# Will this change to a Trainium2 kernel pass its check?

The kernel runs 3 model parts in a row (eva02, sana, gemma270) on the 8 cores of one Trainium2 chip. It is written with Tile and Bass and kept as a source tree under src/, which a build step joins into one file. The check builds it, runs it in the instruction-level simulator with the race detector on, and compares the outputs with a reference. The source before the change passes.

## The change

~~~diff
--- a/src/common/consts.py
+++ b/src/common/consts.py
@@ -18,6 +18,7 @@
     for name, n, dtype in (("ones", 128, BF16), ("ones32", 128, FP32), ("zero", 8, FP32), ("minus_half", 16, FP32), ("spare", 8, FP32)):
         c[name] = shelf.put(name, [128, n], dtype)
     c["hot"] = shelf.put("hot", [128, 4, 128], BF16)
+    c["spare_row"] = c["hot"].rearrange("p a b -> p (a b)")
 def load(m, lane):
     table = m.nc.inline_tensor(np.concatenate([np.eye(128, dtype=np.float32), swap_matrix()], axis=1), name="eye_swap")
     m.preload("Exp")
@@ -78,8 +79,7 @@
             whole = source.shape[0] // 128
             batch.add(lane, self.raw[at : at + whole, :], source[0 : whole * 128].rearrange("(n p) -> n p", p=128))
             if whole < n:
-                rest = source[whole * 128 :]
-                batch.add(lane, self.raw[at + whole : at + n, 0 : rest.shape[0]], rest.unsqueeze(0))
+                batch.add(lane, self.raw[at + whole : at + n, :], source[-128 + source.shape[0] :].unsqueeze(0))
         self.loaded = batch.all
     def turn(self, bank):
         m = self.m
--- a/src/common/norm.py
+++ b/src/common/norm.py
@@ -1,7 +1,6 @@
 from concourse import mybir
 from src.common.arena import FP32
 OP = mybir.AluOpType
-ACT = mybir.ActivationFunctionType
 def rsqrt(m, out, var, eps, after):
     m.dve.wait(after)
     m.pool.wait(m.dve.mark(m.nc.vector.tensor_scalar(out, var, eps, None, OP.add)), m.const["ones_at"])
@@ -13,23 +12,16 @@
         self.stats = shelf.put(f"{name}_stats", [128, pieces, 6], FP32)
         self.mv = shelf.put(f"{name}_mv", [128, 2], FP32)
         self.rstd = shelf.put(f"{name}_rstd", [128, 1], FP32)
-        self.nmr = shelf.put(f"{name}_nmr", [128, 1], FP32)
     def piece(self, i, view, *after):
         self.m.dve.wait(*after)
         self.last = self.m.dve.mark(self.m.nc.vector.bn_stats(self.stats[:, i, :], view))
         return self.last
-    def close(self, eps, for_act=True):
+    def close(self, eps):
         m, v = self.m, self.m.nc.vector
         m.dve.wait(self.last)
-        flat = self.stats.rearrange("p a b -> p (a b)")
-        self.ready = rsqrt(m, self.rstd, self.mv[:, 1:2], eps, m.dve.mark(v.bn_aggr(self.mv, flat)))
-        m.dve.wait(self.ready)
-        if for_act:
-            self.ready_act = m.dve.mark(v.tensor_scalar(self.nmr, self.mv[:, 0:1], self.rstd, -1.0, OP.mult, OP.mult))
-    def rows_dve(self, out, in_):
+        self.joined = m.dve.mark(v.bn_aggr(self.mv, self.stats.rearrange("p a b -> p (a b)")))
+        self.ready = rsqrt(m, self.rstd, self.mv[:, 1:2], eps, self.joined)
+    def rows(self, out, in_):
         self.m.dve.wait(self.ready)
         return self.m.dve.mark(self.m.nc.vector.tensor_scalar(out, in_, self.mv[:, 0:1], self.rstd, OP.subtract, OP.mult))
-    def rows_act(self, out, in_):
-        self.m.act.wait(self.ready_act)
-        return self.m.act.mark(self.m.nc.scalar.activation(out, in_, ACT.Identity, bias=self.nmr, scale=self.rstd))
 
--- a/src/common/stream.py
+++ b/src/common/stream.py
@@ -32,6 +32,11 @@
         load = self.by_name[name]
         self.m.pe.wait(load.ready)
         return self.view(load, part)
+    def use_all(self, name, n):
+        load = self.by_name[name]
+        self.m.pe.wait(load.ready)
+        tiles = sum(shape[1] for _, shape, _ in load.parts)
+        return self.slots[load.slot][:, 0 : tiles * n].rearrange("p (k n) -> p k n", n=n)
     def done(self, name, mark):
         self.by_name[name].freed = mark
     def hold(self, name, *marks):
--- a/src/common/turn.py
+++ b/src/common/turn.py
@@ -12,8 +12,8 @@
 def out_scaled(m, lane, bank, pieces, after):
     lane.wait(after)
     marks = []
-    for at, dst, scale, bias in pieces:
-        src = m.psum.half_words(bank)[0 : dst.shape[0], at : at + dst.shape[1]]
+    for at, dst, scale, bias, *rows in pieces:
+        src = m.psum.half_words(bank)[rows[0] if rows else slice(0, 128), at : at + dst.shape[1]]
         if lane is m.act:
             inst = m.nc.scalar.activation(dst, src, ACT.Identity, bias=bias, scale=scale)
         else:
@@ -27,17 +27,14 @@
     mark = lane.mark(inst)
     m.bank_free(mark, bank)
     return mark
-def own_tokens(m, z, z_marks, out, tiles, banks, scale, bias):
-    marks = [None] * tiles
-    for base in range(0, tiles, 8):
-        for half, lane in ((0, m.act), (1, m.dve)):
-            mine = [k for k in range(base + half, min(base + 8, tiles), 2)]
-            if not mine:
-                continue
-            bank = banks[(base // 8 * 2 + half) % len(banks)]
-            done = blocks(m, bank, [z[:, k * 128 : (k + 1) * 128] for k in mine], [z_marks(k) for k in mine])
-            pieces = [(i * 128, out[:, k, :], scale(k), bias(k)) for i, k in enumerate(mine)]
-            for k, mark in zip(mine, out_scaled(m, lane, bank, pieces, done)):
-                marks[k] = mark
-    return marks
+def normalized(m, moments, x, z, out, pieces, scale, bias, again=()):
+    marks = {}
+    for ks, bank, lane in pieces:
+        cols = slice(ks[0] * 128, ks[-1] * 128 + 128)
+        done = moments.rows(z[:, cols], x[:, cols])
+        turned = blocks(m, bank, [z[:, k * 128 : (k + 1) * 128] for k in ks], [done])
+        places = [(i, k) for i, k in enumerate(ks)] + [(ks.index(b), k) for b, k in again if b in ks]
+        got = out_scaled(m, lane, bank, [(i * 128, out[:, k, :], scale(k), bias(k)) for i, k in places], turned)
+        marks |= {k: mark for (_, k), mark in zip(places, got)}
+    return [marks[k] for k in sorted(marks)]
 
--- /dev/null
+++ b/src/common/warm.py
@@ -0,0 +1,7 @@
+def keep(m, bank, count, *after):
+    m.pe.wait(*after)
+    m.bank_wait(bank)
+    for _ in range(count):
+        inst = m.nc.tensor.matmul(m.psum.bank(bank), m.const["eye"], m.const["spare_row"], start=True, stop=True)
+    m.bank_free(m.pe.mark(inst), bank)
+
--- a/src/eva02/attend.py
+++ b/src/eva02/attend.py
@@ -60,17 +60,17 @@
         peaks.find(m, L, 0, tile, 2 * (tile % 3))
         if tile == 4:
             peaks.to_row(m, L, 0, 0, 6)
-    peaks.find(m, L, 1, 0, 4)
+    peaks.find(m, L, 1, 0, 4, False)
     peaks.to_row(m, L, 0, 1, 7)
     after_rows()
     scores(m, L, 0)
     scores(m, L, 1)
-    peaks.find(m, L, 1, 1, 6)
+    peaks.find(m, L, 1, 1, 6, False)
     for step in range(16):
         values(m, L, step)
         if step < 6:
             scores(m, L, step + 2)
-            peaks.find(m, L, 1, step + 2, 6)
+            peaks.find(m, L, 1, step + 2, 6, False)
         elif step == 6:
             peaks.to_row(m, L, 1, 0, 6)
             peaks.to_row(m, L, 1, 1, 7)
--- a/src/eva02/config.py
+++ b/src/eva02/config.py
@@ -6,6 +6,6 @@
 CHUNK = 448
 HID_CHUNKS = HID // CHUNK
 HID_KT = -(-HID // 128)
-LAST = HID - 128 * (HID_KT - 1)
+OLD = 128 * HID_KT - HID
 SCORE_SCALE = 0.125
 
--- a/src/eva02/ffn.py
+++ b/src/eva02/ffn.py
@@ -33,21 +33,17 @@
     m.dve.wait(last)
     L.half_at = getattr(L, "half_at", []) + [m.dve.mark(m.nc.vector.bn_aggr(L.half[:, g, :], L.stats[g].rearrange("p a b -> p (a b)")))]
     L.peer_half_at = getattr(L, "peer_half_at", []) + [m.exchange.to_peer(f"half{g}", L.half_peer[1 - g], L.half[:, g, :], [L.half_at[g]])]
-def down(m, L, rows, g, base, between=lambda i: None):
-    marks = [None, None]
-    for i in range(4):
-        last = i == 3
-        ks = (9, 10) if last else range(3 * i, 3 * i + 3)
-        parts = [m.stream.use(f"e_down{i}", p) for p in range(2 if last else 1)]
-        rhs = (lambda k, cols: parts[k - 9][:, cols]) if last else (lambda k, cols: parts[0][:, k - 3 * i, cols])
-        lhs = lambda k: L.zhT[0 : (C.LAST if k == 10 else 128), g, k, :]
-        for half in range(2):
-            cols = slice(half * 512, half * 512 + 512)
-            bias = rows.row("eva02_b_down", half * 512, half * 512 + 512) if last and g == 0 else None
-            marks[half] = dense.group(m, base + half, 512, lhs, lambda k: rhs(k, cols), ks, bias, lambda k: L.zhT_at[g][k], i == 0, last)
-        if g == 0:
-            m.stream.done(f"e_down{i}", marks[1])
-        between(i)
+def down(m, L, rows, g, base, between=lambda half: None):
+    marks = []
+    views = [m.stream.use_all(f"e_down{i}", C.D) for i in range(4)]
+    for half in range(2):
+        cols = slice(half * 512, half * 512 + 512)
+        bias = rows.row("eva02_b_down", half * 512, half * 512 + 512) if g == 0 else None
+        rhs = lambda k: views[k // 3][:, k % 3, cols]
+        marks.append(dense.group(m, base + half, 512, lambda k: L.zhT[:, g, k, :], rhs, range(C.HID_KT), bias, lambda k: L.zhT_at[g][k]))
+        between(half)
+    for i in range(4 if g == 0 else 0):
+        m.stream.done(f"e_down{i}", marks[1])
     return marks
 def send_part(m, L, marks, base):
     sent = []
--- a/src/eva02/hidden.py
+++ b/src/eva02/hidden.py
@@ -24,14 +24,14 @@
         L.zh_at[g].append(m.dve.mark(inst))
 def turned(m, L, g, cols, banks, lanes):
     L.zhT_at[g] = [None] * C.HID_KT
+    spans = [(k * 128, k * 128 + 128) for k in range(C.HID_KT - 1)] + [(C.HID - 128, C.HID)]
     for i, (bank, lane) in enumerate(zip(banks, lanes)):
         ks = range(4 * i, min(4 * i + 4, C.HID_KT))
-        blocks = [L.zh[:, g, k * 128 : min((k + 1) * 128, C.HID)] for k in ks]
-        done = turn.blocks(m, bank, blocks, [L.zh_at[g][min((ks[-1] * 128 + 127) // C.CHUNK, C.HID_CHUNKS - 1)]])
+        done = turn.blocks(m, bank, [L.zh[:, g, a:b] for a, b in spans[ks[0] : ks[-1] + 1]], [L.zh_at[g][(spans[ks[-1]][1] - 1) // C.CHUNK]])
         pieces = []
         for j, k in enumerate(ks):
-            n = blocks[j].shape[1]
-            pieces.append((j * 128, L.zhT[0:n, g, k, :], cols.col("eva02_g_hid", k)[0:n, :], cols.col("eva02_b_hid", k)[0:n, :]))
+            rows = slice(C.OLD if k == C.HID_KT - 1 else 0, 128)
+            pieces.append((j * 128, L.zhT[rows, g, k, :], cols.col("eva02_g_hid", k)[rows, :], cols.col("eva02_b_hid", k)[rows, :], rows))
         for k, mark in zip(ks, turn.out_scaled(m, lane, bank, pieces, done)):
             L.zhT_at[g][k] = mark
 
--- a/src/eva02/layer.py
+++ b/src/eva02/layer.py
@@ -1,3 +1,5 @@
+from src.common import warm
+from src.eva02 import config as C
 from src.eva02 import attend, ffn, hidden, norm_in, project, qkv, rope, tokens
 def fill(m, L):
     g, pool = m.nc.gpsimd, m.pool
@@ -8,6 +10,9 @@
             pool.wait(pool.mark(g.memset(L.arm[n][other, h, :], value)))
     L.arm_filled = pool.so_far
     L.va_ones = pool.mark(g.memset(L.va, 1.0))
+def clear_old(m, L):
+    for g in range(2):
+        m.dve.mark(m.nc.vector.memset(L.zhT[0 : C.OLD, g, C.HID_KT - 1, :], 0.0))
 def begin(m, L):
     L.rstd_at, L.z_at, L.turned, L.hT_at = {}, {}, {}, {0: [], 1: []}
     L.raw_at, L.products_at, L.turn_free, L.turns, L.arm_at, L.row_at, L.peak_at, L.mix_at = {}, {}, [None, None], 0, {}, {}, {}, {}
@@ -44,15 +49,17 @@
     rope.combine(m, L, "q", 1)
     qkv.keep_v(m, L, 1)
 def rest(m, L, cols, rows, with_half):
+    clear_old(m, L)
     marks = project.project(m, L, rows)
     project.residual(m, L, marks)
     project.turn_own(m, L, cols)
     ffn.gate_up(m, L, rows)
     L.zh_at, L.zhT_at = {}, {}
     hidden.normalize(m, L, 1)
+    warm.keep(m, 3, 8, L.half_at[1])
     hidden.turned(m, L, 1, cols, (4, 5, 6), (m.act, m.dve, m.act))
     hidden.normalize(m, L, 0)
-    own_turned = lambda i: i == 1 and hidden.turned(m, L, 0, cols, (7, 4, 5), (m.act, m.dve, m.act))
+    own_turned = lambda half: half == 0 and hidden.turned(m, L, 0, cols, (7, 4, 5), (m.act, m.dve, m.act))
     marks = ffn.down(m, L, rows, 1, 0, own_turned)
     ffn.send_part(m, L, marks, 0)
     m.stream.hold("s_o0", L.part_at)
--- a/src/eva02/peaks.py
+++ b/src/eva02/peaks.py
@@ -1,22 +1,26 @@
 from concourse import mybir
 OP = mybir.AluOpType
 ROW = (64, 0)
-def find(m, L, h, tile, pair):
-    q, k = L.arm["q"], L.arm["k"]
+def find(m, L, h, tile, pair, whole=True):
+    q, k, v = L.arm["q"], L.arm["k"], m.nc.vector
+    done = []
     for half in range(2):
         m.pe.wait(L.arm_at["q", tile // 4], L.arm_at["k", half])
         m.bank_wait(pair + half)
         rhs = k[:, h, half * 512 : half * 512 + 512]
-        inst = m.nc.tensor.matmul(m.psum.bank(pair + half), q[:, h, tile * 128 : (tile + 1) * 128], rhs, start=True, stop=True)
-    m.dve.wait(m.pe.mark(inst))
-    both = m.psum.banks(pair, 2).rearrange("p a b -> p (a b)")
-    mark = L.peak_at[h, tile] = m.dve.mark(m.nc.vector.tensor_reduce(L.peak[:, h, tile : tile + 1], both, mybir.AxisListType.X, OP.max))
-    m.bank_free(mark, pair, pair + 1)
+        done.append(m.pe.mark(m.nc.tensor.matmul(m.psum.bank(pair + half), q[:, h, tile * 128 : (tile + 1) * 128], rhs, start=True, stop=True)))
+    for half in range(1 if whole else 2):
+        m.dve.wait(done[1] if whole else done[half])
+        src = m.psum.banks(pair, 2).rearrange("p a b -> p (a b)") if whole else m.psum.bank(pair + half)
+        mark = m.dve.mark(v.tensor_reduce(L.peak[:, h, tile, half : half + 1], src, mybir.AxisListType.X, OP.max))
+        m.bank_free(mark, *((pair, pair + 1) if whole else (pair + half,)))
+    L.peak_at[h, tile] = mark
 def to_row(m, L, h, half, bank):
     tiles = range(half * 4, half * 4 + 4)
     four = slice(half * 4, half * 4 + 4)
-    m.pool.wait(L.peak_at[h, tiles[-1]])
-    m.pe.wait(m.pool.mark(m.nc.gpsimd.tensor_copy(L.peak16[:, h, four], L.peak[:, h, four])))
+    m.dve.wait(L.peak_at[h, tiles[-1]])
+    first, second = L.peak[:, h, four, 0], L.peak[:, h, four, h]
+    m.pe.wait(m.dve.mark(m.nc.vector.tensor_tensor(L.peak16[:, h, four], first, second, OP.max)))
     m.bank_wait(bank)
     row = slice(ROW[h], ROW[h] + 1)
     for i, t in enumerate(tiles):
--- a/src/eva02/plan.py
+++ b/src/eva02/plan.py
@@ -15,7 +15,7 @@
         self.arm = {"q": w.put("qa", [128, 2, C.TOKENS], BF16), "k": w.put("ka", [128, 2, C.TOKENS], BF16)}
         self.va = w.put("va", [128, 8, 2, 66], BF16)
         self.p = w.put("p", [128, 3, C.TOKENS], BF16)
-        self.peak = w.put("peak", [128, 2, 8], FP32)
+        self.peak = w.put("peak", [128, 2, 8, 2], FP32)
         self.peak16 = w.put("peak16", [128, 2, 8], BF16)
         self.over = w.put("over", [128, 2, 8], FP32)
         self.mix = w.put("mix", [128, 8, 128], BF16)
@@ -55,7 +55,7 @@
             out.append(Load(f"e_{n}{c}", [(0, [128, C.KT, C.CHUNK], ktiles(w[n], c * C.CHUNK, (c + 1) * C.CHUNK))]))
     for i in range(3):
         out.append(Load(f"e_down{i}", [(0, [128, 3, C.D], ktiles(w["down"][i * 384 : (i + 1) * 384, :], 0, C.D))]))
-    tail = [(0, [128, C.D], w["down"][1152:1280, :]), (C.D, [C.LAST, C.D], w["down"][1280:1344, :])]
+    tail = [(0, [128, 1, C.D], ktiles(w["down"][1152:1280, :], 0, C.D)), (C.D, [128, 1, C.D], ktiles(w["down"][C.HID - 128 :, :], 0, C.D))]
     out.append(Load("e_down3", tail))
     return out
 
--- a/src/eva02/project.py
+++ b/src/eva02/project.py
@@ -1,21 +1,18 @@
 from concourse import mybir
-from src.common import dense, turn
+from src.common import dense, turn, warm
 from src.common.norm import Moments
 from src.eva02 import config as C
 OP = mybir.AluOpType
 def trade(m, L):
     L.recv_at = m.exchange.spread("mix", L.recv, L.mixT, L.mixT_at, rearrange="R p (S t) -> S p R t")
 def project(m, L, rows):
-    marks = [None, None]
+    marks = []
+    views = [m.stream.use(f"e_o{i}") for i in range(3)]
+    for half in range(2):
+        cols = slice(half * 512, half * 512 + 512)
+        bias = rows.row("eva02_b_o", half * 512, half * 512 + 512)
+        marks.append(dense.group(m, half, 512, lambda k: L.recv[:, k, :], lambda k: views[k // 3][:, k % 3, cols], range(8), bias, lambda k: L.recv_at))
     for i in range(3):
-        w = m.stream.use(f"e_o{i}")
-        ks = range(i * 3, min(i * 3 + 3, 8))
-        for half in range(2):
-            cols = slice(half * 512, half * 512 + 512)
-            bias = rows.row("eva02_b_o", half * 512, half * 512 + 512) if i == 2 else None
-            marks[half] = dense.group(
-                m, half, 512, lambda k: L.recv[:, k, :], lambda k: w[:, k - i * 3, cols], ks, bias, lambda k: L.recv_at, i == 0, i == 2
-            )
         m.stream.done(f"e_o{i}", marks[1])
     return marks
 def residual(m, L, marks):
@@ -27,14 +24,14 @@
         done = m.dve.mark(m.nc.vector.tensor_tensor(L.x1[:, cols], m.psum.bank(half), L.own[:, cols], OP.add))
         m.bank_free(done, half)
         L.mo.piece(half, L.x1[:, cols], done)
+        warm.keep(m, 7, 4, marks[half], done)
     L.mo.close(C.EPS)
-    L.z_own = [L.mo.rows_dve(L.z[:, 0:512], L.x1[:, 0:512]), L.mo.rows_act(L.z[:, 512:1024], L.x1[:, 512:1024])]
+    warm.keep(m, 7, 4, L.mo.joined)
 def turn_own(m, L, cols):
     m.act.wait(cols.ready)
     m.dve.wait(cols.ready)
-    own = turn.own_tokens(
-        m, L.z, lambda k: L.z_own[k // 4], L.zT[0], C.KT, (2, 3), lambda k: cols.col("eva02_g_m", k), lambda k: cols.col("eva02_b_m", k)
-    )
-    peer = m.exchange.to_peer("zT", L.zT[1], L.zT[0], own[-2:])
+    pieces = [((0, 1, 2, 3), 2, m.act), ((4, 5, 6, 7), 3, m.dve)]
+    own = turn.normalized(m, L.mo, L.x1, L.z, L.zT[0], pieces, lambda k: cols.col("eva02_g_m", k), lambda k: cols.col("eva02_b_m", k))
+    peer = m.exchange.to_peer("zT", L.zT[1], L.zT[0], [own[3], own[7]])
     L.zT_at = [own, [peer] * C.KT]
 
--- a/src/gemma270/layer.py
+++ b/src/gemma270/layer.py
@@ -1,9 +1,8 @@
 from src.gemma270 import attend, ffn, project, qkv
-def attention(m, L, y1_at, meanwhile):
+def attention(m, L, y1_at):
     qkv.tokens(m, L, y1_at)
     qkv.project(m, L)
     qkv.heads(m, L)
-    meanwhile()
     attend.scores(m, L)
     attend.softmax(m, L)
     attend.values(m, L)
--- a/src/sana/config.py
+++ b/src/sana/config.py
@@ -5,7 +5,7 @@
 CHUNKS = D // CHUNK
 UP = [(a, min(a + CHUNK, HID)) for a in range(0, HID, CHUNK)]
 HID_KT = -(-HID // 128)
-LAST = HID - 128 * (HID_KT - 1)
+OLD = 128 * HID_KT - HID
 WITH_SUM = HEAD + 1
 GROUPS = HEADS // 4
 STATE = GROUPS * WITH_SUM
--- a/src/sana/ffn.py
+++ b/src/sana/ffn.py
@@ -3,38 +3,40 @@
 from src.sana import config as C
 OP = mybir.AluOpType
 ACT = mybir.ActivationFunctionType
+def clear_old(m, L):
+    for g in range(2):
+        m.dve.mark(m.nc.vector.memset(L.hidT[0 : C.OLD, g, C.HID_KT - 1, :], 0.0))
 def up(m, L, cols):
     L.hidT_at = [[None] * C.HID_KT for _ in range(2)]
     for g, tokens in enumerate((L.hT, L.hT_peer)):
         for c, (a, b) in enumerate(C.UP):
             w = m.stream.use(f"s_up{c}")
             bank = (4 * g + c) % 4
-            tiles = [slice(x, min(x + 128, b - a)) for x in range(0, b - a, 128)]
+            tiles = [slice(x, x + 128) for x in range(0, b - a - 127, 128)]
+            if tiles[-1].stop < b - a:
+                tiles.append(slice(b - a - 128, b - a))
             ready = lambda k: L.h2T_at[k] if g == 0 else L.peer_at
             done = dense.turned(m, bank, lambda k, t: w[:, k, t], lambda k: tokens[:, k, :], tiles, range(C.KT), ready)
             if g == 1:
                 m.stream.done(f"s_up{c}", done)
             m.act.wait(done, cols.ready)
-            for i, t in enumerate(tiles):
-                k, n = a // 128 + i, t.stop - t.start
-                src = m.psum.bank(bank)[0:n, i * 128 : (i + 1) * 128]
-                bias = cols.col("sana_b_mup", k)[0:n, :]
-                L.hidT_at[g][k] = m.act.mark(m.nc.scalar.activation(L.hidT[0:n, g, k, :], src, ACT.Gelu_apprx_tanh, bias=bias, scale=1.0))
+            for i in range(len(tiles)):
+                k = a // 128 + i
+                rows = slice(C.OLD if k == C.HID_KT - 1 else 0, 128)
+                src = m.psum.bank(bank)[rows, i * 128 : (i + 1) * 128]
+                bias = cols.col("sana_b_mup", k)[rows, :]
+                L.hidT_at[g][k] = m.act.mark(m.nc.scalar.activation(L.hidT[rows, g, k, :], src, ACT.Gelu_apprx_tanh, bias=bias, scale=1.0))
             m.bank_free(L.hidT_at[g][k], bank)
 def down(m, L, rows, g, base):
-    marks = [None] * 3
-    for i in range(4):
-        last = i == 3
-        parts = [m.stream.use(f"s_down{i}", p) for p in range(2 if last else 1)]
-        ks = (9, 10, 11) if last else range(3 * i, 3 * i + 3)
-        lhs = lambda k: L.hidT[0 : (C.LAST if k == 11 else 128), g, k, :]
-        for c in range(3):
-            cols = slice(c * C.CHUNK, (c + 1) * C.CHUNK)
-            bias = rows.row("sana_b_mdown", c * C.CHUNK, (c + 1) * C.CHUNK) if last and g == 0 else None
-            rhs = lambda k: parts[1][:, cols] if k == 11 else parts[0][:, k - 3 * i, cols]
-            marks[c] = dense.group(m, base + c, C.CHUNK, lhs, rhs, ks, bias, lambda k: L.hidT_at[g][k], i == 0, last)
-        if g == 0:
-            m.stream.done(f"s_down{i}", marks[2])
+    views = [m.stream.use_all(f"s_down{i}", C.D) for i in range(4)]
+    marks = []
+    for c in range(3):
+        cols = slice(c * C.CHUNK, (c + 1) * C.CHUNK)
+        bias = rows.row("sana_b_mdown", c * C.CHUNK, (c + 1) * C.CHUNK) if g == 0 else None
+        rhs = lambda k: views[k // 3][:, k % 3, cols]
+        marks.append(dense.group(m, base + c, C.CHUNK, lambda k: L.hidT[:, g, k, :], rhs, range(C.HID_KT), bias, lambda k: L.hidT_at[g][k]))
+    for i in range(4 if g == 0 else 0):
+        m.stream.done(f"s_down{i}", marks[2])
     return marks
 def send_part(m, L, marks, base):
     sent = []
--- a/src/sana/layer.py
+++ b/src/sana/layer.py
@@ -1,7 +1,9 @@
+from src.common import warm
 from src.sana import config as C, ffn, mix, norm_in, project, qkv
-def run(m, L, cols, rows, after_norm, meanwhile):
+def run(m, L, cols, rows, meanwhile):
     L.m1.close(C.EPS)
-    after_norm()
+    warm.keep(m, 7, 4)
+    warm.keep(m, 7, 4, L.m1.joined)
     norm_in.turned(m, L, cols)
     m.dve.mark(m.nc.vector.memset(L.part, 0.0))
     qkv.keys(m, L, rows)
@@ -11,6 +13,7 @@
     qkv.queries(m, L, cols)
     mix.total(m, L, got)
     meanwhile()
+    ffn.clear_old(m, L)
     mix.shares(m, L)
     project.project(m, L, rows)
     project.turned(m, L, cols)
--- a/src/sana/norm_in.py
+++ b/src/sana/norm_in.py
@@ -7,18 +7,10 @@
         L.m1.piece(2, L.y0[:, 0:128], after)
     L.m1.piece(half, L.y0[:, half * 512 : half * 512 + 512], after)
 def turned(m, L, cols):
-    z_at = [L.m1.rows_dve(L.z[:, 0:512], L.y0[:, 0:512]), L.m1.rows_act(L.z[:, 512:1024], L.y0[:, 512:1024])]
-    L.hT_at = [None] * C.KT
-    g = lambda k: cols.col("sana_g_a", k)
-    b = lambda k: cols.col("sana_b_a", k)
-    for half, lane in ((0, m.act), (1, m.dve)):
-        mine = list(range(half, 8, 2))
-        lane.wait(cols.ready)
-        done = turn.blocks(m, 4 + half, [L.z[:, k * 128 : (k + 1) * 128] for k in mine], z_at)
-        pieces = [(i * 128, L.hT[:, k, :], g(k), b(k)) for i, k in enumerate(mine)]
-        if half == 0:
-            mine.append(8)
-            pieces.append((0, L.hT[:, 8, :], g(8), b(8)))
-        for k, mark in zip(mine, turn.out_scaled(m, lane, 4 + half, pieces, done)):
-            L.hT_at[k] = mark
+    m.act.wait(cols.ready)
+    m.dve.wait(cols.ready)
+    pieces = [((0, 1, 2, 3), 4, m.act), ((4, 5, 6, 7), 5, m.dve)]
+    L.hT_at = turn.normalized(
+        m, L.m1, L.y0, L.z, L.hT, pieces, lambda k: cols.col("sana_g_a", k), lambda k: cols.col("sana_b_a", k), [(0, 8)]
+    )
 
--- a/src/sana/plan.py
+++ b/src/sana/plan.py
@@ -43,7 +43,7 @@
         out.append(Load(f"s_up{c}", [(0, [128, C.KT, b - a], ktiles(w["mup"], a, b))]))
     for i in range(3):
         out.append(Load(f"s_down{i}", [(0, [128, 3, C.D], ktiles(w["mdown"][i * 384 : (i + 1) * 384, :], 0, C.D))]))
-    tail = [(0, [128, 2, C.D], ktiles(w["mdown"][1152:1408, :], 0, C.D)), (2 * C.D, [C.LAST, C.D], w["mdown"][1408:1440, :])]
+    tail = [(0, [128, 2, C.D], ktiles(w["mdown"][1152:1408, :], 0, C.D)), (2 * C.D, [128, 1, C.D], ktiles(w["mdown"][C.HID - 128 :, :], 0, C.D))]
     out.append(Load("s_down3", tail))
     return out
 
--- a/src/sana/project.py
+++ b/src/sana/project.py
@@ -1,5 +1,5 @@
 from concourse import mybir
-from src.common import dense, turn
+from src.common import dense, turn, warm
 from src.common.norm import Moments
 from src.sana import config as C
 OP = mybir.AluOpType
@@ -17,13 +17,13 @@
                 mark = m.dve.mark(m.nc.vector.tensor_tensor(L.x1[:, lo:hi], m.psum.bank(c)[:, lo - a : hi - a], y, OP.add))
         m.bank_free(mark, c)
         L.m2.piece(c, L.x1[:, a:b], mark)
+    warm.keep(m, 7, 4, mark)
     L.m2.close(C.EPS)
+    warm.keep(m, 7, 4, L.m2.joined)
 def turned(m, L, cols):
-    z = [L.m2.rows_dve(L.z[:, 0:640], L.x1[:, 0:640]), L.m2.rows_act(L.z[:, 640:1152], L.x1[:, 640:1152])]
     m.act.wait(cols.ready)
     m.dve.wait(cols.ready)
-    own = L.h2T_at = turn.own_tokens(
-        m, L.z, lambda k: z[k // 5], L.hT, C.KT, (4, 5, 6, 7), lambda k: cols.col("sana_g_m", k), lambda k: cols.col("sana_b_m", k)
-    )
-    L.peer_at = m.exchange.to_peer("s_hT", L.hT_peer, L.hT, own[-2:])
+    pieces = [((0, 1, 2), 4, m.act), ((3, 4, 5), 5, m.dve), ((6, 7, 8), 6, m.act)]
+    L.h2T_at = turn.normalized(m, L.m2, L.x1, L.z, L.hT, pieces, lambda k: cols.col("sana_g_m", k), lambda k: cols.col("sana_b_m", k))
+    L.peer_at = m.exchange.to_peer("s_hT", L.hT_peer, L.hT, [L.h2T_at[5], L.h2T_at[8]])
 
--- a/src/schedule.py
+++ b/src/schedule.py
@@ -62,20 +62,21 @@
         eva02.rest(m, E, cols, rows, lambda half, mark: norm_in.moments(m, S, half, mark))
         load_cache(m, G, "v", [E.recv_at])
         m.stream.issue(upto="s_up0")
+        there = [m.exchange.to_first("y0", y0_all, E.y, E.y_at)]
     with m.section("sana"):
         m.preload("Gelu_apprx_tanh")
-        there = []
         def while_state_travels():
             gemma_tables.build(m, G, gcols)
             for i in range(len(cache.GROUPS)):
                 cache.turn_keys(m, G, i, 3 + i % 4, (m.act, m.dve)[i % 2])
-        sana.run(m, S, scols, rows, lambda: there.append(m.exchange.to_first("y0", y0_all, E.y, E.y_at)), while_state_travels)
+        sana.run(m, S, scols, rows, while_state_travels)
         m.stream.issue()
         m.exchange.await_at_first(there[0], y0_all)
     store(nc, outs[0], y0_all, E.y)
     with m.section("gemma270_attention"):
         m.preload("Exp")
-        gemma.attention(m, G, S.y_at, lambda: there.append(m.exchange.to_first("y1", y1_all, S.y, [S.y_at])))
+        there.append(m.exchange.to_first("y1", y1_all, S.y, [S.y_at]))
+        gemma.attention(m, G, S.y_at)
         m.exchange.await_at_first(there[1], y1_all)
     store(nc, outs[1], y1_all, S.y)
     with m.section("gemma270_rest"):
~~~

## Review

The change touches bank use, tail tiles, normalisation order, peaks and exchange order across three layers. This listing is to find which files make up src/ and how long they are.

~~~text
$ wc -l src/*
    1 src/NAME
  206 src/build.py
   57 src/common/arena.py
   96 src/common/consts.py
   21 src/common/dense.py
   64 src/common/exchange.py
   77 src/common/machine.py
   34 src/common/norm.py
    5 src/common/order.py
   51 src/common/stream.py
   42 src/common/turn.py
   84 src/eva02/attend.py
   10 src/eva02/config.py
   71 src/eva02/ffn.py
   36 src/eva02/hidden.py
   60 src/eva02/layer.py
   33 src/eva02/norm_in.py
   28 src/eva02/peaks.py
   60 src/eva02/plan.py
   39 src/eva02/project.py
   34 src/eva02/qkv.py
   25 src/eva02/rope.py
   46 src/eva02/tokens.py
   87 src/gemma270/attend.py
   10 src/gemma270/cache.py
    8 src/gemma270/config.py
   73 src/gemma270/ffn.py
   15 src/gemma270/layer.py
   69 src/gemma270/plan.py
   27 src/gemma270/project.py
   54 src/gemma270/qkv.py
   23 src/gemma270/rms.py
   15 src/gemma270/tables.py
   13 src/main.py
   13 src/sana/config.py
   56 src/sana/ffn.py
   19 src/sana/layer.py
   39 src/sana/mix.py
   23 src/sana/norm_in.py
   48 src/sana/plan.py
   28 src/sana/project.py
   48 src/sana/qkv.py
   85 src/schedule.py
 1933 total
~~~

The listing answers that src/ holds about forty files of short length, with src/common/machine.py at 77 lines. How do the lanes, marks, waits and bank_free and bank_wait work there?

~~~text
$ cat -n src/common/machine.py | sed -n '1,77p'
1	from contextlib import contextmanager
2	from concourse import mybir
3	from src.common import arena
4	class Lane:
5	    def __init__(self, tc, engine, name):
6	        self.e = engine
7	        self.sem = tc.alloc_semaphore(f"{name}_count")
8	        self.n, self.seen, self.section = 0, {}, None
9	    def enter(self, section):
10	        self.n, self.section = 0, section
11	        self.seen = {k: v for k, v in self.seen.items() if k[1] is None}
12	    def mark(self, inst):
13	        inst.then_inc(self.sem, 1)
14	        self.n += 1
15	        return (self.sem, self.n, self.section)
16	    @property
17	    def so_far(self):
18	        return (self.sem, self.n, self.section)
19	    def wait(self, *marks):
20	        for m in marks:
21	            if isinstance(m, list):
22	                self.wait(*m)
23	            elif m is not None and m[2] in (None, self.section):
24	                sem, value, section = m
25	                key = (id(sem), section)
26	                if self.seen.get(key, 0) < value:
27	                    self.e.wait_ge(sem, value)
28	                    self.seen[key] = value
29	class Batch:
30	    def __init__(self, tc, name):
31	        self.sem = tc.alloc_semaphore(name)
32	        self.n = 0
33	    def add(self, lane, out, in_):
34	        lane.e.dma_start(out=out, in_=in_).then_inc(self.sem, 16)
35	        self.n += 16
36	    @property
37	    def all(self):
38	        return (self.sem, self.n, None)
39	class Machine:
40	    def __init__(self, tc, ins):
41	        nc = tc.nc
42	        self.tc, self.nc, self.ins = tc, nc, ins
43	        self.pe = Lane(tc, nc.tensor, "pe")
44	        self.act = Lane(tc, nc.scalar, "act")
45	        self.dve = Lane(tc, nc.vector, "dve")
46	        self.pool = Lane(tc, nc.gpsimd, "pool")
47	        self.sp = Lane(tc, nc.sync, "sp")
48	        self.lanes = (self.pe, self.act, self.dve, self.pool, self.sp)
49	        self.sbuf = arena.Sbuf(nc)
50	        self.psum = arena.Psum(nc)
51	        self.const = {}
52	        self.stream = None
53	        self.exchange = None
54	    @contextmanager
55	    def section(self, name):
56	        done = {}
57	        for lane in self.lanes:
58	            lane.enter(name)
59	        self.psum.free = [None] * 8
60	        before = {i.name for i in self.nc.all_instructions()}
61	        with self.tc.tile_critical(name=name, done=done):
62	            self.also = {}
63	            yield self
64	            body = [i for i in self.nc.all_instructions() if i.name not in before]
65	            mine = [*self.sbuf.touched(body), self.psum.t[:]]
66	            for lane in self.lanes[:4]:
67	                if lane.n:
68	                    done[(lane.sem, lane.n)] = mine
69	            for (sem, value, _), tensors in self.also.items():
70	                done[(sem, value)] = tensors
71	    def preload(self, function):
72	        self.nc.scalar.preload_act_table(getattr(mybir.ActivationFunctionType, function))
73	    def bank_wait(self, bank):
74	        self.pe.wait(self.psum.free[bank])
75	    def bank_free(self, mark, *banks):
76	        for b in banks:
77	            self.psum.free[b] = mark
~~~

The listing shows src/schedule.py at 85 lines, where the order of sections and exchanges is set. What is the order of issue?

~~~text
$ cat -n src/schedule.py | sed -n '1,80p'
1	from src.common import consts, order
2	from src.common.arena import Shelf
3	from src.common.exchange import Exchange
4	from src.common.machine import Machine
5	from src.common.stream import Stream
6	from src.eva02 import attend, layer as eva02, project, tokens
7	from src.eva02.plan import Plan as EvaPlan, loads as eva_loads
8	from src.gemma270 import cache, layer as gemma, tables as gemma_tables
9	from src.gemma270.plan import Plan as GemmaPlan, cols as gemma_cols, load_cache, loads as gemma_loads
10	from src.sana import layer as sana, norm_in
11	from src.sana.plan import Plan as SanaPlan, loads as sana_loads
12	EVA_COLS = [("eva02_g_a", 8), ("eva02_b_a", 8), ("eva02_g_m", 8), ("eva02_b_m", 8), ("eva02_g_hid", 11), ("eva02_b_hid", 11), ("eva02_b_q", 1), ("eva02_b_k", 1), ("eva02_b_v", 1)]
13	SANA_COLS = [("sana_g_a", 9), ("sana_b_a", 9), ("sana_g_m", 9), ("sana_b_m", 9), ("sana_b_q", 9), ("sana_b_mup", 12)]
14	ROWS = [("eva02_b_gate", 0, 0), ("sana_b_o", 0, 1344), ("eva02_b_up", 32, 0), ("sana_b_mdown", 32, 1344)]
15	ROWS += [("sana_b_k", 64, 0), ("sana_b_v", 64, 1152), ("eva02_b_o", 96, 0), ("eva02_b_down", 96, 1024)]
16	def store(nc, out, sent, own):
17	    for rows, target in order.halves(own, order.blocks(out[:, :])[0]):
18	        nc.sync.dma_start(out=target, in_=rows)
19	    target = out[:, :].rearrange("(i s r) d -> i s r d", s=8, r=2)
20	    source = sent.rearrange("(s r i) d -> i s r d", s=8, r=2)
21	    nc.sync.dma_start(out=target[:, 1:8], in_=source[:, 1:8], cond=nc.sync.partition_id() == 0)
22	def program(tc, ins, outs):
23	    nc = tc.nc
24	    y0_all = nc.dram_tensor("y0_all", [1024, 1024], outs[0].dtype)[:, :]
25	    y1_all = nc.dram_tensor("y1_all", [1024, 1152], outs[0].dtype)[:, :]
26	    m = Machine(tc, ins)
27	    m.stream, m.exchange = Stream(m), Exchange(m)
28	    m.stream.plan(eva_loads(ins) + sana_loads(ins) + gemma_loads(ins))
29	    E = EvaPlan(m)
30	    S = SanaPlan(m, E.y)
31	    G = GemmaPlan(m, S.y)
32	    shelf = Shelf(m.sbuf, "c", "const")
33	    consts.place(m, shelf)
34	    cols = consts.Columns(m, shelf, "e", EVA_COLS)
35	    scols = consts.Columns(m, shelf, "s", SANA_COLS)
36	    gcols = consts.Columns(m, shelf, "g", gemma_cols())
37	    rows = consts.Rows(m, shelf, 2496)
38	    with m.section("eva02"):
39	        consts.load(m, m.act)
40	        tokens.load_trig(m, E)
41	        tokens.load_all(m, E)
42	        consts.build(m)
43	        for x in (cols, scols, gcols):
44	            x.clear()
45	        cols.load(m.act)
46	        eva02.begin(m, E)
47	        eva02.fill(m, E)
48	        tokens.tables(m, E)
49	        cols.turn(3)
50	        eva02.projections(m, E, cols)
51	        attend.run(m, E, cols, rows.clear)
52	        m.preload("Silu")
53	        m.stream.issue(upto=m.stream.loads[14].name)
54	        load_cache(m, G, "k", E.early_free)
55	        tokens.load_own(m, E)
56	        rows.load(m.sp, ROWS)
57	        scols.load(m.sp)
58	        gcols.load(m.sp)
59	        project.trade(m, E)
60	        scols.turn(3)
61	        gcols.turn(4)
62	        eva02.rest(m, E, cols, rows, lambda half, mark: norm_in.moments(m, S, half, mark))
63	        load_cache(m, G, "v", [E.recv_at])
64	        m.stream.issue(upto="s_up0")
65	    with m.section("sana"):
66	        m.preload("Gelu_apprx_tanh")
67	        there = []
68	        def while_state_travels():
69	            gemma_tables.build(m, G, gcols)
70	            for i in range(len(cache.GROUPS)):
71	                cache.turn_keys(m, G, i, 3 + i % 4, (m.act, m.dve)[i % 2])
72	        sana.run(m, S, scols, rows, lambda: there.append(m.exchange.to_first("y0", y0_all, E.y, E.y_at)), while_state_travels)
73	        m.stream.issue()
74	        m.exchange.await_at_first(there[0], y0_all)
75	    store(nc, outs[0], y0_all, E.y)
76	    with m.section("gemma270_attention"):
77	        m.preload("Exp")
78	        gemma.attention(m, G, S.y_at, lambda: there.append(m.exchange.to_first("y1", y1_all, S.y, [S.y_at])))
79	        m.exchange.await_at_first(there[1], y1_all)
80	    store(nc, outs[1], y1_all, S.y)
~~~

The y0 send moves into section eva02, whose done map in src/common/machine.py names SBUF tensors and PSUM, while y0_all is DRAM. What does src/eva02/plan.py put on which shelf, and with which overlaps, around zhT and peak?

~~~text
$ cat -n src/eva02/plan.py | sed -n '1,60p'
1	from src.common.arena import BF16, FP32, Shelf
2	from src.eva02 import config as C
3	from src.common.stream import Load
4	class Plan:
5	    def __init__(self, m):
6	        s, place = m.sbuf, m.sbuf.place
7	        self.x = place("e_x", [128, 8, C.D], BF16, "early", 0)
8	        self.hT = place("e_hT", [128, C.KT, C.TOKENS], BF16, "early", 16384)
9	        w = Shelf(s, "e", "work")
10	        self.cosT = w.put("cosT", [128, C.TOKENS], BF16)
11	        self.sinT = w.put("sinT", [128, C.TOKENS], BF16)
12	        self.raw = {"q": w.put("qb", [128, C.TOKENS], BF16), "k": w.put("kb", [128, C.TOKENS], BF16)}
13	        self.t1 = w.put("t1", [128, 2, 512], BF16)
14	        self.t2 = w.put("t2", [128, 2, 512], BF16)
15	        self.arm = {"q": w.put("qa", [128, 2, C.TOKENS], BF16), "k": w.put("ka", [128, 2, C.TOKENS], BF16)}
16	        self.va = w.put("va", [128, 8, 2, 66], BF16)
17	        self.p = w.put("p", [128, 3, C.TOKENS], BF16)
18	        self.peak = w.put("peak", [128, 2, 8], FP32)
19	        self.peak16 = w.put("peak16", [128, 2, 8], BF16)
20	        self.over = w.put("over", [128, 2, 8], FP32)
21	        self.mix = w.put("mix", [128, 8, 128], BF16)
22	        self.trig = w.put("trig", [128, 2, 8, 32], BF16)
23	        self.xstats = w.put("xstats", [128, 8, 2, 6], FP32)
24	        self.mv = w.put("mv", [128, 8, 2], FP32)
25	        self.rstd = w.put("rstd", [128, 8], FP32)
26	        self.mixT = place("e_mixT", [128, C.TOKENS], BF16, "work", 38368)
27	        self.own = place("e_own", [128, C.D], BF16, "work", 40416)
28	        self.recv = m.exchange.box("e_recv", [128, 8, 128], BF16)
29	        f = Shelf(s, "f", "work")
30	        self.x1 = f.put("x1", [128, C.D], FP32)
31	        self.z = f.put("z", [128, C.D], BF16)
32	        self.zT = [f.put("zT", [128, C.KT, 128], BF16), m.exchange.box("f_zT_peer", [128, C.KT, 128], BF16)]
33	        self.silu = f.put("silu", [128, 2, C.CHUNK], FP32)
34	        self.hid = f.put("hid", [128, 2, C.HID], FP32)
35	        self.zh = f.put("zh", [128, 2, C.HID], BF16)
36	        self.y = f.put("y", [128, C.D], BF16)
37	        self.zhT = f.put("zhT", [128, 2, C.HID_KT, 128], BF16)
38	        self.part = f.put("part", [128, C.D], BF16)
39	        self.stats = [f.put(f"stats{g}", [128, C.HID_CHUNKS, 6], FP32) for g in range(2)]
40	        self.half = f.put("half", [128, 2, 2], FP32)
41	        self.both = f.put("both", [128, 2, 4], FP32)
42	        self.hrstd = f.put("hrstd", [128, 2], FP32)
43	        self.half_peer = [m.exchange.box(f"f_half_peer{g}", [128, 2], FP32) for g in range(2)]
44	        self.part_peer = m.exchange.box("f_part_peer", [128, C.D], BF16)
45	        self.ffn_shelf = f
46	def ktiles(w, a, b):
47	    return w[:, a:b].rearrange("(k p) n -> p k n", p=128)
48	def loads(ins):
49	    w = {k: ins["eva02_w_" + k] for k in ("q", "k", "v", "o", "gate", "up", "down")}
50	    out = [Load("e_qkv", [(i * 1024, [128, 8, 128], ktiles(w[n], 0, 128)) for i, n in enumerate("qkv")])]
51	    for i, (a, b) in enumerate(((0, 3), (3, 6), (6, 8))):
52	        out.append(Load(f"e_o{i}", [(0, [128, b - a, C.D], ktiles(w["o"][a * 128 : b * 128, :], 0, C.D))]))
53	    for c in range(C.HID_CHUNKS):
54	        for n in ("gate", "up"):
55	            out.append(Load(f"e_{n}{c}", [(0, [128, C.KT, C.CHUNK], ktiles(w[n], c * C.CHUNK, (c + 1) * C.CHUNK))]))
56	    for i in range(3):
57	        out.append(Load(f"e_down{i}", [(0, [128, 3, C.D], ktiles(w["down"][i * 384 : (i + 1) * 384, :], 0, C.D))]))
58	    tail = [(0, [128, C.D], w["down"][1152:1280, :]), (C.D, [C.LAST, C.D], w["down"][1280:1344, :])]
59	    out.append(Load("e_down3", tail))
60	    return out
~~~

In src/eva02/plan.py zhT starts 29952 bytes into work, by f shelf sizes, and peak grows by 64 bytes ahead of mix. Where does src/sana/plan.py put hidT and the tensors of attention, and who shares the bytes that clear_old now writes early?

~~~text
$ cat -n src/sana/plan.py | sed -n '1,48p'
1	from src.common.arena import BF16, FP32, Shelf, region_start
2	from src.common.stream import Load
3	from src.sana import config as C
4	Y0_AT = 27904
5	class Plan:
6	    def __init__(self, m, y0):
7	        self.y0 = y0
8	        assert y0.tensor.manual_sbuf_range[0] == region_start("work") + Y0_AT
9	        w = Shelf(m.sbuf, "s", "work")
10	        self.z = w.put("z", [128, C.D], BF16)
11	        self.hT = w.put("hT", [128, C.KT, 128], BF16)
12	        self.x1 = w.put("x1", [128, C.D], FP32)
13	        self.mix = w.put("mix", [128, C.D], BF16)
14	        self.mixT = w.put("mixT", [128, C.KT, 128], BF16)
15	        self.part = w.put("part", [128, 8 * C.SHARE], FP32)
16	        self.total = w.put("total", [128, C.SHARE], BF16)
17	        self.den = w.put("den", [128, 4, C.GROUPS], FP32)
18	        self.shelf = w
19	        mark = w.at + 1024
20	        w2 = Shelf(m.sbuf, "s", "work", mark)
21	        self.k = w2.put("k", [128, C.D], BF16)
22	        self.v = w2.put("v", [128, C.HEADS, C.WITH_SUM], BF16)
23	        self.qT = w2.put("qT", [128, C.KT, 128], BF16)
24	        assert w2.at <= Y0_AT, w2.at
25	        w3 = Shelf(m.sbuf, "s", "work", mark)
26	        self.hidT = w3.put("hidT", [128, 2, C.HID_KT, 128], BF16)
27	        self.y = w3.put("y", [128, C.D], BF16)
28	        self.sent = w3.put("sent", [128, C.D], BF16)
29	        assert w3.at <= Y0_AT, w3.at
30	        self.hT_peer = m.exchange.box("s_hT_peer", [128, C.KT, 128], BF16)
31	        self.part_peer = m.exchange.box("s_part_peer", [128, C.D], BF16)
32	        self.shares = m.exchange.box("s_shares", [128, 8, C.SHARE], FP32)
33	        self.state = m.exchange.box("s_state", [128, 8 * C.SHARE], BF16)
34	def ktiles(w, a, b):
35	    return w[:, a:b].rearrange("(k p) n -> p k n", p=128)
36	def loads(ins):
37	    w = {k: ins["sana_w_" + k] for k in ("q", "k", "v", "o", "mup", "mdown")}
38	    out = []
39	    for n in "kvqo":
40	        for c in range(C.CHUNKS):
41	            out.append(Load(f"s_{n}{c}", [(0, [128, C.KT, C.CHUNK], ktiles(w[n], c * C.CHUNK, (c + 1) * C.CHUNK))]))
42	    for c, (a, b) in enumerate(C.UP):
43	        out.append(Load(f"s_up{c}", [(0, [128, C.KT, b - a], ktiles(w["mup"], a, b))]))
44	    for i in range(3):
45	        out.append(Load(f"s_down{i}", [(0, [128, 3, C.D], ktiles(w["mdown"][i * 384 : (i + 1) * 384, :], 0, C.D))]))
46	    tail = [(0, [128, 2, C.D], ktiles(w["mdown"][1152:1408, :], 0, C.D)), (2 * C.D, [C.LAST, C.D], w["mdown"][1408:1440, :])]
47	    out.append(Load("s_down3", tail))
48	    return out
~~~

The lines show hidT and the trio k, v, qT starting at one mark of the work shelf, so clear_old writes into bytes of v and qT. Does mix.shares read qT after the memset that precedes it?

~~~text
$ cat -n src/sana/mix.py | sed -n '1,39p'
1	from concourse import mybir
2	from src.common import turn
3	from src.sana import config as C
4	OP = mybir.AluOpType
5	def trade(m, L):
6	    return m.exchange.spread("shares", L.shares, L.part, [L.part_at], rearrange="R p (S c) -> S p R c")
7	def total(m, L, got):
8	    m.dve.wait(got)
9	    with m.nc.allow_low_precision("the sum is fp32, the result is a matmul operand"):
10	        inst = m.nc.vector.tensor_reduce(L.total, L.shares.rearrange("p r c -> p c r"), mybir.AxisListType.X, OP.add)
11	    L.state_at = m.exchange.spread("state", L.state, L.total, [m.dve.mark(inst)], repeat="R p c -> S p (R c)")
12	    m.stream.hold("s_down0", L.state_at)
13	def shares(m, L):
14	    v, t = m.nc.vector, m.nc.tensor
15	    m.pe.wait(L.state_at, L.qT_at)
16	    inst = [None] * 4
17	    for j in range(4):
18	        m.bank_wait(j)
19	    for g in range(C.GROUPS):
20	        for j in range(4):
21	            rows, at = slice(32 * j, 32 * j + 32), slice(g * C.WITH_SUM, (g + 1) * C.WITH_SUM)
22	            inst[j] = t.matmul(m.psum.bank(j)[:, at], L.qT[rows, g, :], L.state[rows, at], start=True, stop=True)
23	    done = [m.pe.mark(i) for i in inst]
24	    sums = [m.psum.bank(j, C.STATE).rearrange("p (g e) -> p g e", e=C.WITH_SUM) for j in range(4)]
25	    for j in range(4):
26	        m.dve.wait(done[j])
27	        mark = m.dve.mark(v.tensor_scalar(L.den[:, j, :], sums[j][:, :, C.HEAD], C.MIX_EPS, None, OP.add))
28	    m.dve.wait(mark)
29	    m.dve.wait(m.dve.mark(v.reciprocal(L.den, L.den)))
30	    out = L.mix.rearrange("p (g j e) -> p g j e", j=4, e=C.HEAD)
31	    for j in range(4):
32	        over = L.den[:, j, :].unsqueeze(2).to_broadcast([128, C.GROUPS, C.HEAD])
33	        mark = m.dve.mark(v.tensor_tensor(out[:, :, j, :], sums[j][:, :, 0 : C.HEAD], over, OP.mult))
34	        m.bank_free(mark, j)
35	    L.mixT_at = []
36	    for bank, lane, ks in ((4, m.act, range(0, 5)), (5, m.dve, range(5, 9))):
37	        done = turn.blocks(m, bank, [L.mix[:, k * 128 : (k + 1) * 128] for k in ks], [mark])
38	        src = m.psum.half_words(bank, len(ks) * 128).rearrange("p (k t) -> p k t", t=128)
39	        L.mixT_at.append(turn.out_plain(m, lane, L.mixT[:, ks[0] : ks[-1] + 1, :], src, bank, done))
~~~

The placing of v and qT was shown, but the order in section sana was not. In which order do meanwhile, mix.total, mix.shares and project run in src/sana/layer.py before the change?

~~~text
$ cat -n src/sana/layer.py | sed -n '1,19p'
1	from src.sana import config as C, ffn, mix, norm_in, project, qkv
2	def run(m, L, cols, rows, after_norm, meanwhile):
3	    L.m1.close(C.EPS)
4	    after_norm()
5	    norm_in.turned(m, L, cols)
6	    m.dve.mark(m.nc.vector.memset(L.part, 0.0))
7	    qkv.keys(m, L, rows)
8	    qkv.values(m, L, rows)
9	    qkv.state(m, L)
10	    got = mix.trade(m, L)
11	    qkv.queries(m, L, cols)
12	    mix.total(m, L, got)
13	    meanwhile()
14	    mix.shares(m, L)
15	    project.project(m, L, rows)
16	    project.turned(m, L, cols)
17	    ffn.up(m, L, cols)
18	    ffn.send_part(m, L, ffn.down(m, L, rows, 1, 4), 4)
19	    ffn.finish(m, L, ffn.down(m, L, rows, 0, 0), 0)
~~~

By src/sana/mix.py line 22 shares reads qT on the PE after waiting for state_at and qT_at, neither of which follows the memset. Which values of SHARE, HID_KT, UP and GROUPS in src/sana/config.py fix the offsets?

~~~text
$ cat -n src/sana/config.py | sed -n '1,13p'
1	D, HID, HEADS, HEAD = 1152, 2880 // 2, 36, 32
2	EPS, MIX_EPS = 1e-5, 1e-6
3	KT = D // 128
4	CHUNK = 384
5	CHUNKS = D // CHUNK
6	UP = [(a, min(a + CHUNK, HID)) for a in range(0, HID, CHUNK)]
7	HID_KT = -(-HID // 128)
8	LAST = HID - 128 * (HID_KT - 1)
9	WITH_SUM = HEAD + 1
10	GROUPS = HEADS // 4
11	STATE = GROUPS * WITH_SUM
12	SHARE = -(-STATE // 8)
13	Y_WIDTH = 1024
~~~

Which rows of qT does src/sana/qkv.py write, on which engine and with which marks?

~~~text
$ cat -n src/sana/qkv.py | sed -n '1,48p'
1	from concourse import mybir
2	from src.common import dense
3	from src.sana import config as C
4	ACT = mybir.ActivationFunctionType
5	OP = mybir.AluOpType
6	BANKS = {"k": 0, "v": 3}
7	def chunk(m, L, rows, n, c):
8	    w = m.stream.use(f"s_{n}{c}")
9	    bias = rows.row(f"sana_b_{n}", c * C.CHUNK, (c + 1) * C.CHUNK)
10	    done = dense.group(m, BANKS[n] + c, C.CHUNK, lambda k: L.hT[:, k, :], lambda k: w[:, k, :], range(C.KT), bias, lambda k: L.hT_at[k])
11	    m.stream.done(f"s_{n}{c}", done)
12	    return done
13	def keys(m, L, rows):
14	    for c in range(C.CHUNKS):
15	        m.act.wait(chunk(m, L, rows, "k", c))
16	        mark = m.act.mark(m.nc.scalar.activation(L.k[:, c * C.CHUNK : (c + 1) * C.CHUNK], m.psum.bank(c, C.CHUNK), ACT.Relu, bias=m.const["zero"][:, 0:1]))
17	        m.bank_free(mark, c)
18	    L.k_at = mark
19	def values(m, L, rows):
20	    m.dve.mark(m.nc.vector.memset(L.v[:, :, C.HEAD : C.WITH_SUM], 1.0))
21	    for c in range(C.CHUNKS):
22	        m.dve.wait(chunk(m, L, rows, "v", c))
23	        src = m.psum.bank(3 + c, C.CHUNK).rearrange("p (h e) -> p h e", e=C.HEAD)
24	        mark = m.dve.mark(m.nc.vector.tensor_copy(L.v[:, c * 12 : (c + 1) * 12, 0 : C.HEAD], src))
25	        m.bank_free(mark, 3 + c)
26	    L.v_at = mark
27	def state(m, L):
28	    m.pe.wait(L.k_at, L.v_at)
29	    m.bank_wait(6)
30	    for h in range(C.HEADS):
31	        g, j = divmod(h, 4)
32	        out = m.psum.bank(6)[32 * j : 32 * j + 32, g * C.WITH_SUM : (g + 1) * C.WITH_SUM]
33	        inst = m.nc.tensor.matmul(out, L.k[:, h * 32 : h * 32 + 32], L.v[:, h, :], start=True, stop=True)
34	    m.dve.wait(m.pe.mark(inst))
35	    L.part_at = m.dve.mark(m.nc.vector.tensor_copy(L.part[:, 0 : C.STATE], m.psum.bank(6, C.STATE)))
36	    m.bank_free(L.part_at, 6)
37	def queries(m, L, cols):
38	    L.qT_at = []
39	    for c in range(C.CHUNKS):
40	        w = m.stream.use(f"s_q{c}")
41	        done = dense.turned(m, c, lambda k, t: w[:, k, t * 128 : (t + 1) * 128], lambda k: L.hT[:, k, :], range(3), range(C.KT))
42	        m.stream.done(f"s_q{c}", done)
43	        m.act.wait(done, cols.ready)
44	        for t in range(3):
45	            src = m.psum.bank(c)[:, t * 128 : (t + 1) * 128]
46	            mark = m.act.mark(m.nc.scalar.activation(L.qT[:, c * 3 + t, :], src, ACT.Relu, bias=cols.col("sana_b_q", c * 3 + t), scale=1.0))
47	        m.bank_free(mark, c)
48	        L.qT_at.append(mark)
~~~

How do gate_up, send_part and finish use and free banks?

~~~text
$ cat -n src/eva02/ffn.py | sed -n '1,71p'
1	from concourse import mybir
2	from src.common import dense
3	from src.eva02 import config as C
4	OP = mybir.AluOpType
5	ACT = mybir.ActivationFunctionType
6	PAIRS = ((4, 5), (6, 7), (0, 1))
7	def gate_up(m, L, rows):
8	    silu_free = [None, None]
9	    for n in range(2 * C.HID_CHUNKS):
10	        g, c = divmod(n, C.HID_CHUNKS)
11	        banks = PAIRS[n % 3]
12	        a, b = c * C.CHUNK, (c + 1) * C.CHUNK
13	        marks = {}
14	        for bank, name in zip(banks, ("gate", "up")):
15	            w = m.stream.use(f"e_{name}{c}")
16	            bias = rows.row(f"eva02_b_{name}", a, b)
17	            marks[name] = dense.group(m, bank, C.CHUNK, lambda k: L.zT[g][:, k, :], lambda k: w[:, k, :], range(C.KT), bias, lambda k: L.zT_at[g][k])
18	            if g == 1:
19	                m.stream.done(f"e_{name}{c}", marks[name])
20	        s = L.silu[:, n % 2, :]
21	        m.act.wait(marks["gate"], silu_free[n % 2])
22	        act = m.act.mark(m.nc.scalar.activation(s, m.psum.bank(banks[0], C.CHUNK), ACT.Silu, bias=m.const["zero"][:, 0:1], scale=1.0))
23	        m.bank_free(act, banks[0])
24	        m.dve.wait(act, marks["up"])
25	        done = m.dve.mark(m.nc.vector.tensor_tensor(L.hid[:, g, a:b], s, m.psum.bank(banks[1], C.CHUNK), OP.mult))
26	        m.bank_free(done, banks[1])
27	        silu_free[n % 2] = done
28	        m.dve.wait(done)
29	        last = m.dve.mark(m.nc.vector.bn_stats(L.stats[g][:, c, :], L.hid[:, g, a:b]))
30	        if c == C.HID_CHUNKS - 1:
31	            share_moments(m, L, g, last)
32	def share_moments(m, L, g, last):
33	    m.dve.wait(last)
34	    L.half_at = getattr(L, "half_at", []) + [m.dve.mark(m.nc.vector.bn_aggr(L.half[:, g, :], L.stats[g].rearrange("p a b -> p (a b)")))]
35	    L.peer_half_at = getattr(L, "peer_half_at", []) + [m.exchange.to_peer(f"half{g}", L.half_peer[1 - g], L.half[:, g, :], [L.half_at[g]])]
36	def down(m, L, rows, g, base, between=lambda i: None):
37	    marks = [None, None]
38	    for i in range(4):
39	        last = i == 3
40	        ks = (9, 10) if last else range(3 * i, 3 * i + 3)
41	        parts = [m.stream.use(f"e_down{i}", p) for p in range(2 if last else 1)]
42	        rhs = (lambda k, cols: parts[k - 9][:, cols]) if last else (lambda k, cols: parts[0][:, k - 3 * i, cols])
43	        lhs = lambda k: L.zhT[0 : (C.LAST if k == 10 else 128), g, k, :]
44	        for half in range(2):
45	            cols = slice(half * 512, half * 512 + 512)
46	            bias = rows.row("eva02_b_down", half * 512, half * 512 + 512) if last and g == 0 else None
47	            marks[half] = dense.group(m, base + half, 512, lhs, lambda k: rhs(k, cols), ks, bias, lambda k: L.zhT_at[g][k], i == 0, last)
48	        if g == 0:
49	            m.stream.done(f"e_down{i}", marks[1])
50	        between(i)
51	    return marks
52	def send_part(m, L, marks, base):
53	    sent = []
54	    for half, lane in ((0, m.act), (1, m.dve)):
55	        cols = slice(half * 512, half * 512 + 512)
56	        lane.wait(marks[half])
57	        inst = (m.nc.scalar.copy if lane is m.act else m.nc.vector.tensor_copy)(L.part[:, cols], m.psum.bank(base + half))
58	        sent.append(lane.mark(inst))
59	        m.bank_free(sent[-1], base + half)
60	    L.part_at = m.exchange.to_peer("part", L.part_peer, L.part, sent)
61	def finish(m, L, marks, base, with_half):
62	    v = m.nc.vector
63	    m.dve.wait(L.part_at)
64	    m.dve.wait(m.dve.mark(v.tensor_tensor(L.x1, L.x1, L.part_peer, OP.add)))
65	    L.y_at = []
66	    for half in range(2):
67	        cols = slice(half * 512, half * 512 + 512)
68	        m.dve.wait(marks[half])
69	        L.y_at.append(m.dve.mark(v.tensor_tensor(L.y[:, cols], m.psum.bank(base + half), L.x1[:, cols], OP.add)))
70	        m.bank_free(L.y_at[-1], base + half)
71	        with_half(half, L.y_at[-1])
~~~

The ffn lines show bank 3 outside PAIRS. The destination height in src/eva02/norm_in.py is unseen and would now meet a 128-row source in out_scaled. Do its pieces span all 128 partitions?

~~~text
$ cat -n src/eva02/norm_in.py | sed -n '1,33p'
1	from concourse import mybir
2	from src.common import turn
3	from src.common.norm import rsqrt
4	from src.eva02 import config as C
5	OP = mybir.AluOpType
6	def stats(m, L, tiles):
7	    v, dve = m.nc.vector, m.dve
8	    for t in tiles:
9	        dve.wait(L.x_at[t])
10	        for h in range(2):
11	            L.stats_at = dve.mark(v.bn_stats(L.xstats[:, t, h, :], L.x[:, t, h * 512 : (h + 1) * 512]))
12	def join(m, L, g):
13	    m.dve.wait(L.stats_at)
14	    for t in range(g * 4, g * 4 + 4):
15	        last = m.dve.mark(m.nc.vector.bn_aggr(L.mv[:, t, :], L.xstats[:, t, :, :].rearrange("p a b -> p (a b)")))
16	    L.rstd_at[g] = rsqrt(m, L.rstd[:, g * 4 : g * 4 + 4], L.mv[:, g * 4 : g * 4 + 4, 1], C.EPS, last)
17	def normalize(m, L, g):
18	    m.dve.wait(L.rstd_at[g])
19	    for t in range(g * 4, g * 4 + 4):
20	        x = L.x[:, t, :]
21	        L.z_at[t] = m.dve.mark(m.nc.vector.tensor_scalar(x, x, L.mv[:, t, 0:1], L.rstd[:, t : t + 1], OP.subtract, OP.mult))
22	def transposes(m, L, g):
23	    for i in range(4):
24	        sources = [L.x[:, g * 4 + t, k * 128 : (k + 1) * 128] for k in (2 * i, 2 * i + 1) for t in range(4)]
25	        L.turned[g, i] = turn.blocks(m, 4 * g + i, sources, [L.z_at[g * 4 + t] for t in range(4)])
26	def leave(m, L, g, cols, lanes):
27	    for i, lane in enumerate(lanes):
28	        pieces = [
29	            (j * 512, L.hT[:, 2 * i + j, g * 512 : (g + 1) * 512], cols.col("eva02_g_a", 2 * i + j), cols.col("eva02_b_a", 2 * i + j))
30	            for j in range(2)
31	        ]
32	        lane.wait(cols.ready)
33	        L.hT_at[g] += turn.out_scaled(m, lane, 4 * g + i, pieces, L.turned[g, i])
~~~

What do the helpers blocks and out_plain in src/common/turn.py wait for and free?

~~~text
$ cat -n src/common/turn.py | sed -n '1,42p'
1	from concourse import mybir
2	OP = mybir.AluOpType
3	ACT = mybir.ActivationFunctionType
4	def blocks(m, bank, sources, after=()):
5	    m.pe.wait(m.const["eye_at"], *after)
6	    m.bank_wait(bank)
7	    out = m.psum.half_words(bank)
8	    for i, src in enumerate(sources):
9	        n = src.shape[1]
10	        inst = m.nc.tensor.transpose(out[0:n, i * 128 : i * 128 + src.shape[0]], src, m.const["eye"][0 : src.shape[0], 0 : src.shape[0]])
11	    return m.pe.mark(inst)
12	def out_scaled(m, lane, bank, pieces, after):
13	    lane.wait(after)
14	    marks = []
15	    for at, dst, scale, bias in pieces:
16	        src = m.psum.half_words(bank)[0 : dst.shape[0], at : at + dst.shape[1]]
17	        if lane is m.act:
18	            inst = m.nc.scalar.activation(dst, src, ACT.Identity, bias=bias, scale=scale)
19	        else:
20	            inst = m.nc.vector.tensor_scalar(dst, src, scale, bias, OP.mult, OP.add)
21	        marks.append(lane.mark(inst))
22	    m.bank_free(marks[-1], bank)
23	    return marks
24	def out_plain(m, lane, dst, src, bank, after):
25	    lane.wait(after)
26	    inst = m.nc.scalar.copy(dst, src) if lane is m.act else m.nc.vector.tensor_copy(dst, src)
27	    mark = lane.mark(inst)
28	    m.bank_free(mark, bank)
29	    return mark
30	def own_tokens(m, z, z_marks, out, tiles, banks, scale, bias):
31	    marks = [None] * tiles
32	    for base in range(0, tiles, 8):
33	        for half, lane in ((0, m.act), (1, m.dve)):
34	            mine = [k for k in range(base + half, min(base + 8, tiles), 2)]
35	            if not mine:
36	                continue
37	            bank = banks[(base // 8 * 2 + half) % len(banks)]
38	            done = blocks(m, bank, [z[:, k * 128 : (k + 1) * 128] for k in mine], [z_marks(k) for k in mine])
39	            pieces = [(i * 128, out[:, k, :], scale(k), bias(k)) for i, k in enumerate(mine)]
40	            for k, mark in zip(mine, out_scaled(m, lane, bank, pieces, done)):
41	                marks[k] = mark
42	    return marks
~~~

The out_scaled sources in eva02/norm_in have 128 rows. The memset of hidT in bytes of qT, with no wait before mix.shares reads them, decides the answer. What does the check report on the changed kernel?

## Verdict

1. The change zeroes hidT rows 0 to 95 of tile 11 in ffn.clear_old, called after meanwhile and before mix.shares. Before, hidT was first written in ffn.up, after project.
2. src/sana/plan.py starts the shelf of k, v, qT and the shelf of hidT at one mark. After k (2304 bytes) and v (2376, rounded to 2400), qT covers bytes 4704 to 7008 from the mark. hidT g=1 tile 11 lies at 23*256 = 5888 to 6144, inside qT tiles 4 and 5.
3. mix.shares line 22 reads qT rows 0 to 127 on PE. PE waits for state_at, qT_at and banks 0 to 3. The state send waits on a DVE mark from total, before the memset, and bank frees also precede it. Nothing orders the DVE memset against this read; zeros may land first.
4. PE read of v is closed: state makes DVE wait on it, before the memset.
5. eva02 clear_old is at work bytes 32512 and 35328; rstd ends at 32512 after peak grows. Marks on zh cover its PE reads.
6. One eva02 filler uses bank 3, outside PAIRS, the others bank 7; warm.keep calls bank_wait. out_scaled sources in norm_in have 128 rows.
7. y0_all is missing from eva02's done map. Whether Tile refuses it stays open. The race weighs most and likely fires first.

Forecast: data race.

## The check

~~~text
tile_stack_eva02_sana_gemma270.py: 42 modules, 1771 lines
E   concourse.bass_interp.WorkerRaceCondition: Worker process crashed during simulation: 2 (exit code 1), 3 (exit code 1), 4 (exit code 1), 5 (exit code 1), 6 (exit code 1), 7 (exit code 1), 8 (exit code 1)
E   Worker 2 raised bass_rust.RaceCondition: Single-core race (core 1)
E   READ(timed_kernel/s_qT_146) without proper synchronization with prior op WRITE(timed_kernel/s_hidT_147) which is DVE instruction #182, but this READ is only synchronized with DVE instructions through #178.
E   Prior Instruction I-3222 : DVE Memset out=[dt.uint32@timed_kernel/s_hidT_147_set+1472:[[1536, 96], [1, 64]]] mode=Const constant=0  update:S[dve_count]++1 layer=timed_kernel
E   Current Instruction I-3241 :  PE Matmult out=[dt.float32@banks_set+132:[[4096, 128], [1, 33]]] in=[dt.bfloat16@timed_kernel/s_state_153_set+132:[[304, 32], [1, 33]], dt.bfloat16@timed_kernel/s_qT_146_set+512:[[1152, 32], [1, 128]]] start_tensor_calc=True stop_tensor_calc=True tile_size=(32, 128) tile_position=(0, 0)  layer=timed_kernel
E   Prior WRITE AP: PhysicalAccessPattern(ap=[[1536, 96], [1, 64]], offset=1472, dtype=dt.uint32, dynamic_ap_info=None, memref='timed_kernel/s_hidT_147', memsetref='timed_kernel/s_hidT_147_set', shape_register=None, bass_ap=None)
E   Current READ AP: PhysicalAccessPattern(ap=[[1152, 32], [1, 128]], offset=512, dtype=dt.bfloat16, dynamic_ap_info=None, memref='timed_kernel/s_qT_146', memsetref='timed_kernel/s_qT_146_set', shape_register=None, bass_ap=None)
E   Shadow view of prior WRITE:1427
E   Shadow view of current READ:1485
E   Prior Instruction Traceback:
E     File "test_sim_stack_eva02_sana_gemma270.py", line 1161, in test_tile_stack_eva02_sana_gemma270
E       _rtest()
E     File "test_sim_stack_eva02_sana_gemma270.py", line 867, in test_tile_stack_eva02_sana_gemma270
E       _ret = tile_stack_eva02_sana_gemma270_kernel(tc, ins, outs)
E     File "src/main.py:13, in tile_stack_eva02_sana_gemma270_kernel
E       schedule__program(tc, ins, outs)
E     File "src/schedule.py:72, in schedule__program
E       sana_layer__run(m, S, scols, rows, while_state_travels)
E     File "src/sana/layer.py:16, in sana_layer__run
E       sana_ffn__clear_old(m, L)
E     File "src/sana/ffn.py:8, in sana_ffn__clear_old
E       m.dve.mark(m.nc.vector.memset(L.hidT[0 : sana_config__OLD, g, sana_config__HID_KT - 1, :], 0.0))
E   Current Instruction Traceback:
E     File "test_sim_stack_eva02_sana_gemma270.py", line 1161, in test_tile_stack_eva02_sana_gemma270
E       _rtest()
E     File "test_sim_stack_eva02_sana_gemma270.py", line 867, in test_tile_stack_eva02_sana_gemma270
E       _ret = tile_stack_eva02_sana_gemma270_kernel(tc, ins, outs)
E     File "src/main.py:13, in tile_stack_eva02_sana_gemma270_kernel
E       schedule__program(tc, ins, outs)
E     File "src/schedule.py:72, in schedule__program
E       sana_layer__run(m, S, scols, rows, while_state_travels)
E     File "src/sana/layer.py:17, in sana_layer__run
E       sana_mix__shares(m, L)
E     File "src/sana/mix.py:22, in sana_mix__shares
E       inst[j] = t.matmul(m.psum.bank(j)[:, at], L.qT[rows, g, :], L.state[rows, at], start=True, stop=True)
E   caused by RuntimeError: in instruction I-3241: OpDebugInfo(OpDebugInfoData { op_name: None, tensorizer_id: None, filename: Some("tile_stack_eva02_sana_gemma270.py"), lineno: Some(1536), bass_funcname: Some("sana_mix__shares"), kernel_name: Some("test_tile_stack_eva02_sana_gemma270:timed_kernel"), 
E   (The other workers' errors are in this exception's `raised`, and on stderr.)
1 failed
~~~

## Finding the cause

The report names the DVE memset of s_hidT (DVE instruction 182) against the PE read of s_qT at mix.py line 22, with PE synchronised through DVE 178. In the changed src/sana/layer.py, which calls stand around clear_old?

~~~text
$ cat -n src/sana/layer.py | sed -n '1,22p'
1	from src.common import warm
2	from src.sana import config as C, ffn, mix, norm_in, project, qkv
3	def run(m, L, cols, rows, meanwhile):
4	    L.m1.close(C.EPS)
5	    warm.keep(m, 7, 4)
6	    warm.keep(m, 7, 4, L.m1.joined)
7	    norm_in.turned(m, L, cols)
8	    m.dve.mark(m.nc.vector.memset(L.part, 0.0))
9	    qkv.keys(m, L, rows)
10	    qkv.values(m, L, rows)
11	    qkv.state(m, L)
12	    got = mix.trade(m, L)
13	    qkv.queries(m, L, cols)
14	    mix.total(m, L, got)
15	    meanwhile()
16	    ffn.clear_old(m, L)
17	    mix.shares(m, L)
18	    project.project(m, L, rows)
19	    project.turned(m, L, cols)
20	    ffn.up(m, L, cols)
21	    ffn.send_part(m, L, ffn.down(m, L, rows, 1, 4), 4)
22	    ffn.finish(m, L, ffn.down(m, L, rows, 0, 0), 0)
~~~

In the changed src/sana/project.py, which DVE marks after shares does the PE wait for before ffn.down reads hidT, so that a later memset is still ahead of those reads?

~~~text
$ cat -n src/sana/project.py | sed -n '1,29p'
1	from concourse import mybir
2	from src.common import dense, turn, warm
3	from src.common.norm import Moments
4	from src.sana import config as C
5	OP = mybir.AluOpType
6	def project(m, L, rows):
7	    L.m2 = Moments(m, L.shelf, "s_m2", C.CHUNKS)
8	    for c in range(C.CHUNKS):
9	        w = m.stream.use(f"s_o{c}")
10	        a, b = c * C.CHUNK, (c + 1) * C.CHUNK
11	        done = dense.group(m, c, C.CHUNK, lambda k: L.mixT[:, k, :], lambda k: w[:, k, :], range(C.KT), rows.row("sana_b_o", a, b), lambda k: L.mixT_at)
12	        m.stream.done(f"s_o{c}", done)
13	        m.dve.wait(done)
14	        for lo, hi in ((a, min(b, C.Y_WIDTH)), (C.Y_WIDTH, b)):
15	            if lo < hi:
16	                y = L.y0[:, lo % C.Y_WIDTH : lo % C.Y_WIDTH + hi - lo]
17	                mark = m.dve.mark(m.nc.vector.tensor_tensor(L.x1[:, lo:hi], m.psum.bank(c)[:, lo - a : hi - a], y, OP.add))
18	        m.bank_free(mark, c)
19	        L.m2.piece(c, L.x1[:, a:b], mark)
20	    warm.keep(m, 7, 4, mark)
21	    L.m2.close(C.EPS)
22	    warm.keep(m, 7, 4, L.m2.joined)
23	def turned(m, L, cols):
24	    m.act.wait(cols.ready)
25	    m.dve.wait(cols.ready)
26	    pieces = [((0, 1, 2), 4, m.act), ((3, 4, 5), 5, m.dve), ((6, 7, 8), 6, m.act)]
27	    L.h2T_at = turn.normalized(m, L.m2, L.x1, L.z, L.hT, pieces, lambda k: cols.col("sana_g_m", k), lambda k: cols.col("sana_b_m", k))
28	    L.peer_at = m.exchange.to_peer("s_hT", L.hT_peer, L.hT, [L.h2T_at[5], L.h2T_at[8]])
~~~

The changed project.py answers it: its x1 marks and m2.joined come from DVE work behind shares, and the PE waits for both in warm.keep before ffn.down. The patch moves clear_old behind mix.shares. Does the check then pass, or does another part of the change fail?

The report names DVE instruction 182, the Memset of s_hidT from ffn.clear_old, as unordered against the PE matmul that reads s_qT group 4 at src/sana/mix.py line 22; PE is synchronised with DVE only through 178. src/sana/plan.py starts hidT on the bytes of k, v and qT, and tile 11 of g=1 lies inside qT tiles 4 and 5. The change put ffn.clear_old at line 16 of src/sana/layer.py, ahead of mix.shares, the read of qT. PE waits there for state_at, qT_at and its banks, none of which follow the memset. Behind mix.shares, DVE has already waited for the four PE marks in done, so the memset follows the reads, and PE's later waits for m2 marks cover its own reads of hidT.

~~~diff
--- a/src/sana/layer.py
+++ b/src/sana/layer.py
@@ -13,8 +13,8 @@
     qkv.queries(m, L, cols)
     mix.total(m, L, got)
     meanwhile()
+    mix.shares(m, L)
     ffn.clear_old(m, L)
-    mix.shares(m, L)
     project.project(m, L, rows)
     project.turned(m, L, cols)
     ffn.up(m, L, cols)
~~~

The race between s_hidT and s_qT should be gone, because DVE waits for the marks of all four row groups of matmuls before the memset. The check likely passes. The parts of gemma270 behind the point of the stop were not yet run and remain a smaller risk.

~~~text
tile_stack_eva02_sana_gemma270.py: 42 modules, 1771 lines
Relative error of output 0 in the simulator: 4.702e-03
Relative error of output 1 in the simulator: 4.268e-03
Relative error of output 2 in the simulator: 5.590e-03
1 passed
~~~

The fix was run again with one part left out at a time (lines of the changed kernel):
- src/sana/layer.py:16: needed; without it: E   AttributeError: 'sana_plan__Plan' object has no attribute 'mixT_at'
- src/sana/layer.py:17: needed; without it: E   concourse.bass_interp.WorkerRaceCondition: Worker process crashed during simulation: 1 (exit code 1), 2 (exit code 1), 3 (exit code 1), 4 (exit code 1), 5 (exit code 1), 6 (exit code 1), 7 (exit c

## Why

src/sana/plan.py starts the shelf of k, v and qT and the shelf of hidT at one mark, so tile 11 of hidT for g=1 shares bytes with qT tiles 4 and 5. The change called ffn.clear_old before mix.shares, where the PE waits for state_at, qT_at and banks 0 to 3, none of which follows the DVE memset. The run raised RaceCondition: the read of s_qT at src/sana/mix.py line 22 was synchronized with DVE through #178, while the memset was #182. With clear_old behind mix.shares, where DVE waits for the PE marks in done, the check passed.

In these runs, zeroing part of hidT over qT's bytes failed when issued before the matmuls that read qT, and held when hidT's first write was issued after mix.shares.

Read before the verdict: src/common/machine.py:1-77, src/schedule.py:1-80, src/eva02/plan.py:1-60, src/sana/plan.py:1-48, src/sana/mix.py:1-39, src/sana/layer.py:1-19, src/sana/config.py:1-13, src/sana/qkv.py:1-48, src/eva02/ffn.py:1-71, src/eva02/norm_in.py:1-33, src/common/turn.py:1-42.
